# Will this change to a Trainium2 kernel pass its check?

The kernel runs 3 model parts in a row (ditl, santa, persimmon) on the 8 cores of one Trainium2 chip. It is written with Tile and Bass and kept as a source tree under src/, which a build step joins into one file. The check builds it, runs it in the instruction-level simulator with the race detector on, and compares the outputs with a reference. The source before the change passes.

## The change

~~~diff
--- a/src/common/consts.py
+++ b/src/common/consts.py
@@ -6,17 +6,17 @@
 FAR_BELOW = -(2.0**100)
 MEANS = (8, 16)
 TABLE = (
-    ("ident", (P, P), BF16, "start", "s.down.2", 85280),
-    ("ident_f32", (P, P), F32, "start", "p.attn", 159264),
-    ("ones", (P, P), BF16, "start", "s.attn.a", 158240),
-    ("mask_qk", (P, P), BF16, "d.mod", "s.attn.a", 144160),
-    ("mask_kq", (P, P), BF16, "d.mod", "s.attn.a", 121376),
-    ("centred_8", (P, 8, 48), F32, "d.out.a", "d.fin.b", 101408),
-    ("square_8", (P, 8, 48), BF16, "d.out.a", "d.fin.b", 95008),
+    ("ident", (P, P), BF16, "start", "s.down.2", 88352),
+    ("ident_f32", (P, P), F32, "start", "p.attn", 190240),
+    ("ones", (P, P), BF16, "start", "s.attn.a", 121376),
+    ("mask_qk", (P, P), BF16, "d.mod", "s.attn.a", 145952),
+    ("mask_kq", (P, P), BF16, "d.mod", "s.attn.a", 144160),
+    ("centred_8", (P, 8, 48), F32, "d.out.a", "d.fin.b", 117792),
+    ("square_8", (P, 8, 48), BF16, "d.out.a", "d.fin.b", 103200),
     ("centred_16", (P, 16, 48), F32, "s.out.a", "p.qkv", 139808),
     ("square_16", (P, 16, 48), BF16, "s.out.a", "p.qkv", 6144),
-    ("mean_8", (P, P), BF16, "start", "d.fin.b", 94752),
-    ("mean_16", (P, P), BF16, "start", "p.qkv", 202944),
+    ("mean_8", (P, P), BF16, "start", "d.fin.b", 102944),
+    ("mean_16", (P, P), BF16, "start", "p.qkv", 186912),
 )
 def regions():
     return [Region(*row) for row in TABLE]
--- a/src/common/pace.py
+++ b/src/common/pace.py
@@ -1,5 +1,7 @@
 from dataclasses import dataclass, field
 HOP = 0.06
+LOW = {"second": 0.6, "first": 1.0}
+STAGES = ("shift", "second", "first", "third")
 def dve_max(columns):
     return 0.16 + columns / 960
 def act_exp(columns):
@@ -27,6 +29,17 @@
             "third": lambda: self.weighted.get(u),
         }[stage]()
         return None if needs is None else max(self.pe, needs)
+    def choose(self, filler):
+        starts = {s: at for s in STAGES if (at := self.ready(s)) is not None}
+        now = [s for s in starts if starts[s] <= self.pe + 0.05]
+        ahead = {"second": self.act - self.pe, "first": self.dve - self.pe}
+        hungry = [s for s in now if s == "shift" or s in LOW and ahead[s] < LOW[s]]
+        for stage in (*hungry, *(s for s in now if s == "third")):
+            return stage, starts[stage]
+        if filler or not starts:
+            return "filler", self.pe
+        stage = min(starts, key=starts.get)
+        return stage, starts[stage]
     def take(self, stage, us, start):
         u, i = self.at[stage]
         self.pe = start + us
--- a/src/ditl/plan.py
+++ b/src/ditl/plan.py
@@ -3,7 +3,7 @@
 from src.common.geometry import P
 TABLE = (
     ("d_rows", (P, 128), BF16, "start", "start", 49120),
-    ("d_cols", (P, 32), F32, "start", "d.out.c", 6912),
+    ("d_cols", (P, 32), F32, "start", "d.out.c", 6144),
     ("d_cond", (8, 128), BF16, "start", "start", 49376),
     ("d_silu", (P, 8), BF16, "start", "start", 7552),
     ("d_mod_rows", (48, 128), F32, "start", "d.mod", 24000),
@@ -11,63 +11,63 @@
     ("d_mod_own", (6, 128), F32, "start", "start", 7040),
     ("d_mod", (P, 8, 6), F32, "d.mod", "d.fin.b", 119584),
     ("d_mod_bf", (P, 48), BF16, "d.mod", "d.mod", 28640),
-    ("d_gain", (P, 16), F32, "d.mod", "d.out.c", 7296),
+    ("d_gain", (P, 16), F32, "d.mod", "d.out.c", 7040),
     ("d_bias", (P, 8), F32, "d.mod", "d.down.b", 119776),
     ("d_pick", (P, 16), BF16, "start", "d.mod", 24512),
-    ("d_xf", (P, 8, 128), F32, "d.mod", "d.fin.b", 115488),
-    ("d_h1", (P, 8, 1024), BF16, "start", "d.attn.a", 95008),
+    ("d_xf", (P, 8, 128), F32, "d.mod", "d.fin.b", 94752),
+    ("d_h1", (P, 8, 1024), BF16, "start", "d.attn.a", 103200),
     ("d_w_mod", (P, 8, 768), BF16, "start", "start", 24544),
     ("d_w_qkv", (P, 8, 3, 128), BF16, "start", "d.attn.a", 138016),
-    ("d_w_o", (P, 8, 1024), BF16, "d.mod", "d.out.c", 169504),
-    ("d_w_up", (P, 8, 512), BF16, "d.mod", "d.down.b", 144416),
+    ("d_w_o", (P, 8, 1024), BF16, "d.mod", "d.out.c", 166944),
+    ("d_w_up", (P, 8, 512), BF16, "d.mod", "d.down.b", 146208),
     ("d_w_down", (P, 4, 1024), BF16, "d.mod", "d.down.b", 74016),
-    ("d_q0", (P, 1024), BF16, "d.mod", "d.attn.a", 154656),
-    ("d_q1", (P, 1024), BF16, "d.mod", "d.out.a", 111392),
-    ("d_k0", (P, 1024), BF16, "d.mod", "d.attn.a", 185888),
-    ("d_k1", (P, 1024), BF16, "d.mod", "d.out.a", 152608),
-    ("d_v", (P, 8, 2, 65), BF16, "d.mod", "d.out.a", 91680),
+    ("d_q0", (P, 1024), BF16, "d.mod", "d.attn.a", 156448),
+    ("d_q1", (P, 1024), BF16, "d.mod", "d.out.a", 84288),
+    ("d_k0", (P, 1024), BF16, "d.mod", "d.attn.a", 158496),
+    ("d_k1", (P, 1024), BF16, "d.mod", "d.out.a", 154400),
+    ("d_v", (P, 8, 2, 65), BF16, "d.mod", "d.out.a", 82208),
     ("d_x_a", (P, 3, 1024), BF16, "start", "d.mod", 7616),
     ("d_xn_a", (P, 3, 1024), BF16, "start", "start", 36832),
-    ("d_mixed_a", (48, 8, 128), BF16, "start", "d.out.a", 113440),
-    ("d_xr_a", (P, 8, 48), BF16, "d.out.a", "d.out.a", 97312),
-    ("d_ht_a", (P, 8, 48), BF16, "d.out.a", "d.out.b", 93760),
-    ("d_h_a", (P, 8, 8, 48), BF16, "start", "d.out.c", 768),
-    ("d_hid_a", (P, 4, 384), BF16, "d.attn.c", "d.down.a", 97312),
-    ("d_part_a", (P, 8, 8, 48), BF16, "d.down.a", "d.fin.a", 174368),
-    ("d_parts_a", (P, 8, 8, 48), BF16, "d.out.b", "d.fin.a", 109088),
+    ("d_mixed_a", (48, 8, 128), BF16, "start", "d.out.a", 100896),
+    ("d_xr_a", (P, 8, 48), BF16, "d.out.a", "d.out.a", 103968),
+    ("d_ht_a", (P, 8, 48), BF16, "d.out.a", "d.out.b", 87104),
+    ("d_h_a", (P, 8, 8, 48), BF16, "start", "d.out.c", 0),
+    ("d_hid_a", (P, 4, 384), BF16, "d.attn.c", "d.down.a", 98848),
+    ("d_part_a", (P, 8, 8, 48), BF16, "d.down.a", "d.fin.a", 168992),
+    ("d_parts_a", (P, 8, 8, 48), BF16, "d.out.b", "d.fin.a", 111648),
     ("d_y_a", (P, 8, 48), BF16, "d.fin.a", "s.up.a", 158496),
     ("d_x_b", (P, 3, 1024), BF16, "start", "d.mod", 13760),
     ("d_xn_b", (P, 3, 1024), BF16, "start", "start", 42976),
-    ("d_mixed_b", (48, 8, 128), BF16, "start", "d.out.b", 82976),
-    ("d_xr_b", (P, 8, 48), BF16, "d.out.b", "d.out.b", 92448),
-    ("d_ht_b", (P, 8, 48), BF16, "d.out.b", "d.out.c", 91680),
-    ("d_h_b", (P, 8, 8, 48), BF16, "start", "d.down.a", 193728),
-    ("d_hid_b", (P, 4, 384), BF16, "d.down.a", "d.fin.a", 169536),
+    ("d_mixed_b", (48, 8, 128), BF16, "start", "d.out.b", 98848),
+    ("d_xr_b", (P, 8, 48), BF16, "d.out.b", "d.out.b", 82976),
+    ("d_ht_b", (P, 8, 48), BF16, "d.out.b", "d.out.c", 82208),
+    ("d_h_b", (P, 8, 8, 48), BF16, "start", "d.down.a", 193824),
+    ("d_hid_b", (P, 4, 384), BF16, "d.down.a", "d.fin.a", 177920),
     ("d_part_b", (P, 8, 8, 48), BF16, "d.down.a", "d.down.b", 88608),
-    ("d_parts_b", (P, 8, 8, 48), BF16, "d.out.b", "d.fin.b", 102944),
-    ("d_y_b", (P, 8, 48), BF16, "d.fin.b", "s.up.a", 77792),
+    ("d_parts_b", (P, 8, 8, 48), BF16, "d.out.b", "d.fin.b", 103968),
+    ("d_y_b", (P, 8, 48), BF16, "d.fin.b", "s.up.a", 79360),
     ("d_x_c", (P, 2, 1024), BF16, "start", "d.mod", 19904),
     ("d_xn_c", (P, 2, 1024), BF16, "d.mod", "d.mod", 24544),
-    ("d_mixed_c", (32, 8, 128), BF16, "start", "d.out.c", 165920),
+    ("d_mixed_c", (32, 8, 128), BF16, "start", "d.out.c", 183328),
     ("d_xr_c", (P, 8, 32), BF16, "d.out.c", "d.out.c", 82976),
     ("d_ht_c", (P, 8, 32), BF16, "d.out.c", "d.fin.a", 119808),
-    ("d_h_c", (P, 8, 8, 32), BF16, "d.out.b", "d.down.b", 152608),
-    ("d_hid_c", (P, 4, 256), BF16, "d.fin.a", "d.down.b", 180512),
-    ("d_part_c", (P, 8, 8, 32), BF16, "d.down.b", "s.attn.a", 126240),
-    ("d_parts_c", (P, 8, 8, 32), BF16, "d.fin.a", "d.fin.b", 97312),
-    ("d_y_c", (P, 8, 32), BF16, "d.fin.b", "s.up.b", 81696),
+    ("d_h_c", (P, 8, 8, 32), BF16, "d.out.b", "d.down.b", 154400),
+    ("d_hid_c", (P, 4, 256), BF16, "d.fin.a", "d.down.b", 175136),
+    ("d_part_c", (P, 8, 8, 32), BF16, "d.down.b", "s.attn.a", 130848),
+    ("d_parts_c", (P, 8, 8, 32), BF16, "d.fin.a", "d.fin.b", 98848),
+    ("d_y_c", (P, 8, 32), BF16, "d.fin.b", "s.up.b", 80128),
     ("d_yrows0", (48, 1024), BF16, "s.up.a", "s.up.b", 9248),
     ("d_yrows1", (48, 1024), BF16, "s.up.a", "s.up.a", 11296),
-    ("d_every0", (P, 3, 1024), BF16, "s.out.b", "s.up.b", 15872),
-    ("d_every1", (P, 3, 1024), BF16, "s.out.b", "s.up.b", 22016),
-    ("d_every2", (P, 2, 1024), BF16, "s.out.b", "s.down.5", 28416),
-    ("d_mrow0", (P, 3, 128), BF16, "start", "d.out.c", 73248),
-    ("d_mrow1", (P, 3, 128), BF16, "start", "d.out.c", 0),
-    ("d_v_bias", (P, 128), BF16, "d.mod", "d.attn.a", 82208),
-    ("d_mt", (P, 8, 48), BF16, "d.out.a", "d.out.c", 82208),
-    ("d_gated", (P, 8, 48), F32, "d.out.a", "d.fin.b", 95776),
-    ("d_w0", (P, 8, 384), BF16, "start", "d.out.b", 85536),
-    ("d_w1", (P, 8, 384), BF16, "start", "d.out.b", 159776),
+    ("d_every0", (P, 3, 1024), BF16, "s.out.b", "s.up.b", 63680),
+    ("d_every1", (P, 3, 1024), BF16, "s.out.b", "s.up.b", 49344),
+    ("d_every2", (P, 2, 1024), BF16, "s.out.b", "s.down.5", 59584),
+    ("d_mrow0", (P, 3, 128), BF16, "start", "d.out.c", 6272),
+    ("d_mrow1", (P, 3, 128), BF16, "start", "d.out.c", 73248),
+    ("d_v_bias", (P, 128), BF16, "d.mod", "d.attn.a", 86336),
+    ("d_mt", (P, 8, 48), BF16, "d.out.a", "d.out.c", 86336),
+    ("d_gated", (P, 8, 48), F32, "d.out.a", "d.fin.b", 110112),
+    ("d_w0", (P, 8, 384), BF16, "start", "d.out.b", 88608),
+    ("d_w1", (P, 8, 384), BF16, "start", "d.out.b", 160800),
 )
 def regions():
     return [Region(*row) for row in TABLE]
--- a/src/persimmon/plan.py
+++ b/src/persimmon/plan.py
@@ -2,46 +2,46 @@
 from src.common.env import BF16, F32
 from src.common.geometry import P
 TABLE = (
-    ("p_rows", (P, 128), BF16, "d.mod", "d.down.a", 7040),
-    ("p_cols", (P, 34), F32, "d.down.a", "p.attn", 190496),
-    ("p_keys0", (P, 6, 2, 128), BF16, "d.down.a", "p.attn", 184352),
+    ("p_rows", (P, 128), BF16, "d.mod", "d.down.a", 7360),
+    ("p_cols", (P, 34), F32, "d.down.a", "p.attn", 199968),
+    ("p_keys0", (P, 6, 2, 128), BF16, "d.down.a", "p.attn", 200128),
     ("p_keys1", (P, 6, 2, 128), BF16, "d.down.a", "p.attn", 3072),
-    ("p_keys2", (P, 6, 2, 128), BF16, "d.down.a", "p.attn", 85536),
+    ("p_keys2", (P, 6, 2, 128), BF16, "d.down.a", "p.attn", 85280),
     ("p_keys3", (P, 6, 2, 128), BF16, "d.down.a", "p.attn", 82208),
-    ("p_keys4", (P, 6, 2, 128), BF16, "d.down.a", "p.attn", 187424),
-    ("p_keys5", (P, 6, 2, 128), BF16, "d.down.a", "p.attn", 199872),
-    ("p_keys6", (P, 6, 2, 128), BF16, "d.down.a", "p.attn", 190656),
+    ("p_keys4", (P, 6, 2, 128), BF16, "d.down.a", "p.attn", 190752),
+    ("p_keys5", (P, 6, 2, 128), BF16, "d.down.a", "p.attn", 183840),
+    ("p_keys6", (P, 6, 2, 128), BF16, "d.down.a", "p.attn", 187168),
     ("p_keys7", (P, 6, 2, 128), BF16, "d.down.a", "p.attn", 0),
     ("p_v_past", (P, 48, 4, 64), BF16, "p.qkv", "p.attn", 108064),
-    ("p_w_qkv", (P, 16, 3, 256), BF16, "s.out.b", "p.qkv", 159776),
+    ("p_w_qkv", (P, 16, 3, 256), BF16, "s.out.b", "p.qkv", 159264),
     ("p_w_o", (P, 16, 256), BF16, "s.up.b", "s.down.2", 146976),
-    ("p_b_qkv", (48, 3, 256), BF16, "s.out.b", "p.qkv", 73696),
-    ("p_turn", (48, 2, 16), BF16, "s.out.b", "p.qkv", 81632),
-    ("p_gains", (48, 2, 64), BF16, "s.out.b", "p.qkv", 75232),
-    ("p_pick_row", (P, 64), BF16, "s.out.b", "p.attn", 69376),
-    ("p_pick_head", (P, 128), BF16, "s.out.b", "p.attn", 28160),
-    ("p_y1", (P, 16, 16), BF16, "s.down.5", "p.attn", 25792),
-    ("p_y1_all", (P, 8, 16, 16), BF16, "s.up.b", "p.qkv", 32512),
-    ("p_x", (P, 16, 48), BF16, "p.qkv", "p.qkv", 30464),
-    ("p_x_own", (P, 2, 48), BF16, "p.qkv", "s.down.2", 25600),
+    ("p_b_qkv", (48, 3, 256), BF16, "s.out.b", "p.qkv", 80640),
+    ("p_turn", (48, 2, 16), BF16, "s.out.b", "p.qkv", 16512),
+    ("p_gains", (48, 2, 64), BF16, "s.out.b", "p.qkv", 15872),
+    ("p_pick_row", (P, 64), BF16, "s.out.b", "p.attn", 16384),
+    ("p_pick_head", (P, 128), BF16, "s.out.b", "p.attn", 16128),
+    ("p_y1", (P, 16, 16), BF16, "s.down.5", "p.attn", 67776),
+    ("p_y1_all", (P, 8, 16, 16), BF16, "s.up.b", "p.qkv", 55488),
+    ("p_x", (P, 16, 48), BF16, "p.qkv", "p.qkv", 59584),
+    ("p_x_own", (P, 2, 48), BF16, "p.qkv", "s.down.2", 61632),
     ("p_xn", (P, 16, 48), BF16, "p.qkv", "p.qkv", 155680),
     ("p_h", (P, 16, 48), BF16, "p.qkv", "p.qkv", 157216),
-    ("p_qkv", (48, 3, 4, 64), F32, "p.qkv", "p.qkv", 15872),
-    ("p_sq", (48, 2, 4, 64), F32, "p.qkv", "p.qkv", 28416),
-    ("p_qk", (48, 2, 256), BF16, "p.qkv", "p.attn", 26304),
-    ("p_v_rows", (48, 256), BF16, "p.qkv", "p.attn", 27328),
+    ("p_qkv", (48, 3, 4, 64), F32, "p.qkv", "p.qkv", 49344),
+    ("p_sq", (48, 2, 4, 64), F32, "p.qkv", "p.qkv", 52416),
+    ("p_qk", (48, 2, 256), BF16, "p.qkv", "p.attn", 68288),
+    ("p_v_rows", (48, 256), BF16, "p.qkv", "p.attn", 69312),
     ("p_q_pairs", (P, 2, 2, 64), BF16, "p.qkv", "p.attn", 155168),
-    ("p_v_cols", (P, 2, 48), BF16, "p.attn", "p.attn", 27872),
+    ("p_v_cols", (P, 2, 48), BF16, "p.attn", "p.attn", 15872),
     ("p_s_cols", (P, 2, 2, 64), F32, "p.qkv", "p.attn", 132640),
-    ("p_s_new", (P, 2), F32, "p.qkv", "p.attn", 27840),
+    ("p_s_new", (P, 2), F32, "p.qkv", "p.attn", 63360),
     ("p_w_rows", (P, 2, 128), BF16, "p.attn", "p.attn", 6336),
     ("p_w_cols", (P, 2, 2, 64), BF16, "p.attn", "p.attn", 6848),
     ("p_new_diag", (P, 2, 64), BF16, "p.attn", "p.attn", 7360),
     ("p_mix", (P, 2, 48), BF16, "p.attn", "s.down.2", 6144),
-    ("p_mix_all", (P, 8, 2, 48), BF16, "p.qkv", "s.down.2", 24064),
+    ("p_mix_all", (P, 8, 2, 48), BF16, "p.qkv", "s.down.2", 61824),
     ("p_y", (P, 2, 48), BF16, "s.down.2", "s.down.2", 4608),
     ("p_yrows", (48, 256), BF16, "s.down.2", "s.down.2", 4096),
-    ("p_every", (48, 8, 256), BF16, "p.attn", "s.down.2", 32512),
+    ("p_every", (48, 8, 256), BF16, "p.attn", "s.down.2", 78016),
 )
 def regions():
     return [Region(*row) for row in TABLE]
--- a/src/santa/plan.py
+++ b/src/santa/plan.py
@@ -2,63 +2,63 @@
 from src.common.env import BF16, F32
 from src.common.geometry import P
 TABLE = (
-    ("s_rows", (P, 128), BF16, "d.mod", "d.down.a", 7360),
-    ("s_cols", (P, 108), F32, "d.down.a", "s.out.b", 73248),
-    ("s_vec_bf", (P, 108), BF16, "d.down.a", "s.out.a", 174144),
+    ("s_rows", (P, 128), BF16, "d.mod", "d.down.a", 7104),
+    ("s_cols", (P, 108), F32, "d.down.a", "s.out.b", 73280),
+    ("s_vec_bf", (P, 108), BF16, "d.down.a", "s.out.a", 177696),
     ("s_w_in", (P, 16, 4, 128), BF16, "d.mod", "d.down.a", 121632),
-    ("s_w_one", (P, 8, 4, 128), BF16, "d.down.a", "s.attn.a", 159776),
-    ("s_bias", (P, 4), F32, "d.down.a", "s.attn.a", 169504),
+    ("s_w_one", (P, 8, 4, 128), BF16, "d.down.a", "s.attn.a", 160800),
+    ("s_bias", (P, 4), F32, "d.down.a", "s.attn.a", 73248),
     ("s_up_bias", (P, 8), F32, "s.out.a", "s.up.b", 7680),
     ("s_w_o", (P, 16, 2048), BF16, "d.attn.a", "s.out.a", 7712),
     ("s_w_up", (P, 16, 1024), BF16, "s.attn.a", "s.up.b", 88608),
-    ("s_w_down", (P, 8, 2048), BF16, "s.out.b", "p.out", 36608),
-    ("s_k", (P, 768), BF16, "d.fin.a", "s.attn.a", 130336),
+    ("s_w_down", (P, 8, 2048), BF16, "s.out.b", "p.out", 16576),
+    ("s_k", (P, 768), BF16, "d.fin.a", "s.attn.a", 136480),
     ("s_v", (P, 6, 130), BF16, "d.fin.a", "s.attn.a", 6144),
-    ("s_q", (P, 2, 768), BF16, "d.fin.a", "s.attn.a", 121632),
-    ("s_xf", (P, 16, 96), F32, "d.fin.a", "s.down.2", 193728),
-    ("s_y", (P, 16, 96), BF16, "s.down.5", "s.down.2", 100896),
+    ("s_q", (P, 2, 768), BF16, "d.fin.a", "s.attn.a", 127776),
+    ("s_xf", (P, 16, 96), F32, "d.fin.a", "s.down.2", 193824),
+    ("s_y", (P, 16, 96), BF16, "s.down.5", "s.down.2", 104992),
     ("s_kv_own_a", (48, 2, 128), BF16, "d.fin.a", "d.fin.b", 120320),
-    ("s_kv_in_a", (P, 3, 2, 128), BF16, "d.out.b", "s.attn.a", 167968),
-    ("s_n1_a", (P, 8, 48), BF16, "d.fin.a", "d.down.b", 156704),
+    ("s_kv_in_a", (P, 3, 2, 128), BF16, "d.out.b", "s.attn.a", 159264),
+    ("s_n1_a", (P, 8, 48), BF16, "d.fin.a", "d.down.b", 144416),
     ("s_h1_a", (P, 8, 8, 48), BF16, "d.out.b", "s.attn.a", 138016),
-    ("s_mixed_a", (48, 8, 256), BF16, "d.fin.b", "s.out.a", 73696),
+    ("s_mixed_a", (48, 8, 256), BF16, "d.fin.b", "s.out.a", 73728),
     ("s_xr_a", (P, 16, 48), BF16, "s.out.a", "s.out.a", 135200),
     ("s_ht_a", (P, 16, 48), BF16, "s.out.a", "s.attn.b", 133664),
-    ("s_h_a", (P, 8, 16, 48), BF16, "d.fin.b", "s.up.a", 145952),
+    ("s_h_a", (P, 8, 16, 48), BF16, "d.fin.b", "s.up.a", 146208),
     ("s_hid_a", (P, 8, 384), BF16, "s.out.b", "p.out", 133664),
-    ("s_yrows0", (48, 2048), BF16, "p.attn", "s.down.2", 28416),
-    ("s_kv_own_b", (48, 2, 128), BF16, "d.fin.b", "s.out.a", 183840),
-    ("s_kv_in_b", (P, 3, 2, 128), BF16, "d.fin.a", "s.attn.a", 124704),
-    ("s_n1_b", (P, 8, 48), BF16, "d.fin.b", "s.out.a", 183072),
-    ("s_h1_b", (P, 8, 8, 48), BF16, "d.fin.a", "s.attn.a", 131872),
-    ("s_mixed_b", (48, 8, 256), BF16, "d.fin.b", "s.out.a", 178976),
+    ("s_yrows0", (48, 2048), BF16, "p.attn", "s.down.2", 73920),
+    ("s_kv_own_b", (48, 2, 128), BF16, "d.fin.b", "s.out.a", 183296),
+    ("s_kv_in_b", (P, 3, 2, 128), BF16, "d.fin.a", "s.attn.a", 134944),
+    ("s_n1_b", (P, 8, 48), BF16, "d.fin.b", "s.out.a", 182528),
+    ("s_h1_b", (P, 8, 8, 48), BF16, "d.fin.a", "s.attn.a", 121632),
+    ("s_mixed_b", (48, 8, 256), BF16, "d.fin.b", "s.out.a", 168992),
     ("s_xr_b", (P, 16, 48), BF16, "s.out.a", "s.out.b", 142880),
     ("s_ht_b", (P, 16, 48), BF16, "s.out.b", "s.up.b", 7712),
     ("s_h_b", (P, 8, 16, 48), BF16, "s.out.a", "s.up.b", 121376),
-    ("s_hid_b", (P, 8, 384), BF16, "s.up.b", "p.qkv", 75488),
+    ("s_hid_b", (P, 8, 384), BF16, "s.up.b", "p.qkv", 73920),
     ("s_yrows2", (16, 2048), BF16, "s.down.2", "end", 0),
     ("s_yrows1", (48, 2048), BF16, "s.down.2", "end", 6336),
     ("s_part_0", (P, 8, 16, 16), BF16, "s.down.5", "p.out", 7680),
-    ("s_part_1", (P, 8, 16, 16), BF16, "s.down.5", "s.down.2", 103968),
-    ("s_mrow0", (P, 3, 256), BF16, "d.fin.b", "s.up.a", 78560),
+    ("s_part_1", (P, 8, 16, 16), BF16, "s.down.5", "s.down.2", 63680),
+    ("s_mrow0", (P, 3, 256), BF16, "d.fin.b", "s.up.a", 77824),
     ("s_mrow1", (P, 3, 256), BF16, "d.fin.b", "s.up.a", 144416),
     ("s_kv_bias", (P, 2, 128), BF16, "d.fin.a", "d.fin.b", 120832),
     ("s_mt", (P, 16, 48), BF16, "s.out.a", "s.out.a", 136736),
-    ("s_parts_0", (P, 8, 16, 16), BF16, "s.up.b", "p.attn", 69504),
-    ("s_parts_1", (P, 8, 16, 16), BF16, "p.qkv", "s.down.2", 19968),
-    ("s_parts_2", (P, 8, 16, 16), BF16, "p.attn", "s.down.2", 11776),
+    ("s_parts_0", (P, 8, 16, 16), BF16, "s.up.b", "p.attn", 69824),
+    ("s_parts_1", (P, 8, 16, 16), BF16, "p.qkv", "s.down.2", 100896),
+    ("s_parts_2", (P, 8, 16, 16), BF16, "p.attn", "s.down.2", 57536),
     ("s_parts_3", (P, 8, 16, 16), BF16, "s.up.b", "p.qkv", 11776),
     ("s_parts_4", (P, 8, 16, 16), BF16, "s.up.b", "p.qkv", 142880),
     ("s_parts_5", (P, 8, 16, 16), BF16, "s.up.b", "s.down.5", 155168),
     ("s_every_3", (P, 3, 2048), BF16, "p.qkv", "p.out", 88608),
-    ("s_every_0", (P, 2, 2048), BF16, "p.attn", "end", 73600),
-    ("s_every_2", (P, 1, 2048), BF16, "p.attn", "end", 15872),
-    ("s_folding", (P, 512), F32, "d.down.a", "d.down.a", 180512),
+    ("s_every_0", (P, 2, 2048), BF16, "p.attn", "end", 49344),
+    ("s_every_2", (P, 1, 2048), BF16, "p.attn", "end", 11776),
+    ("s_folding", (P, 512), F32, "d.down.a", "d.down.a", 175136),
     ("s_probe", (1, 1), BF16, "s.out.b", "s.out.b", 9248),
-    ("s_w0", (P, 6, 384), BF16, "d.fin.b", "s.attn.b", 174368),
-    ("s_w1", (P, 6, 384), BF16, "d.fin.b", "s.attn.b", 169536),
-    ("s_diag0", (P, 3, 128), BF16, "d.fin.b", "s.attn.b", 80864),
-    ("s_diag1", (P, 3, 128), BF16, "d.fin.b", "s.attn.b", 80096),
+    ("s_w0", (P, 6, 384), BF16, "d.fin.b", "s.attn.b", 173088),
+    ("s_w1", (P, 6, 384), BF16, "d.fin.b", "s.attn.b", 177920),
+    ("s_diag0", (P, 3, 128), BF16, "d.fin.b", "s.attn.b", 81408),
+    ("s_diag1", (P, 3, 128), BF16, "d.fin.b", "s.attn.b", 80640),
 )
 def regions():
     return [Region(*row) for row in TABLE]
~~~

## Review

The diff moves many offsets in four TABLE lists of Region rows and adds a method choose to src/common/pace.py. The first question, taken from the diff's Region(*row) lines, is where Region is defined, who consumes regions(), and whether choose, LOW or STAGES has a caller.

~~~text
$ grep -rnE 'Region|regions\(|\.choose\(|\bLOW\b|STAGES|def choose|Pace\(|\.arena|Arena' src
src/ditl/plan.py:1:from src.common.arena import Region
src/ditl/plan.py:72:def regions():
src/ditl/plan.py:73:    return [Region(*row) for row in TABLE]
src/main.py:3:from src.common.arena import Arena
src/main.py:19:        arena = Arena(tc, stack, schedule.regions(), schedule.STAGES)
src/schedule.py:14:STAGES = (
src/schedule.py:18:def regions():
src/schedule.py:19:    return consts.regions() + d_regions() + s_regions() + p_regions()
src/schedule.py:47:            env.arena.enter(stage)
src/schedule.py:50:    assert not env.arena.strays, "\n".join(sorted(env.arena.strays))
src/common/arena.py:8:class Region:
src/common/arena.py:29:class Arena:
src/common/arena.py:53:        self.arena, self.firsts, self.name, self.turn = arena, firsts, name, 0
src/common/arena.py:57:        return self.arena.bank(first, shape, dtype, self.name)
src/common/arena.py:60:        self.arena, self.names, self.turn = arena, names, 0
src/common/arena.py:62:        r = self.arena.regions[self.names[self.turn % len(self.names)]]
src/common/arena.py:63:        self.arena.check(r.name)
src/common/arena.py:65:        return self.arena.sbuf.tile(list(shape or r.shape), dtype or r.dtype, name=r.name, offset=r.at)
src/common/consts.py:3:from src.common.arena import Region
src/common/consts.py:21:def regions():
src/common/consts.py:22:    return [Region(*row) for row in TABLE]
src/common/env.py:24:        self.live[name] = self.arena.take(name)
src/common/env.py:27:        self.arena.check(name)
src/common/attention.py:74:    pace = Pace(
src/common/exchange.py:11:        tiles = {name: self.env.arena.take(name) for name in self.groups[self.at]}
src/santa/plan.py:1:from src.common.arena import Region
src/santa/plan.py:63:def regions():
src/santa/plan.py:64:    return [Region(*row) for row in TABLE]
src/persimmon/plan.py:1:from src.common.arena import Region
src/persimmon/plan.py:46:def regions():
src/persimmon/plan.py:47:    return [Region(*row) for row in TABLE]
src/build.py:3:The modules import each other as usual, by full path: "from src.common.arena import place", "from src.common import arena".
src/program.py:1:from src.common.arena import Banks, Slots
src/program.py:13:        self.env, arena = env, env.arena
~~~

The grep shows STAGES at src/schedule.py:14, read by src/main.py:19, Region at src/common/arena.py:8, and no line calling choose. The diff adds a second STAGES in src/common/pace.py, so a flat join could let one replace the other. How does src/build.py treat two modules with the same top-level name?

~~~text
$ cat -n src/build.py | sed -n '1,75p'
1	"""Joins the modules under src/ into the graded kernel file: python src/build.py [output file].
2	
3	The modules import each other as usual, by full path: "from src.common.arena import place", "from src.common import arena".
4	The walk starts at src/main.py. In the joined file each module's top-level names get the module's path as a prefix, so two
5	modules may use the same name. Not supported: "import *", imports of src modules inside a function, look-ups of a
6	module's names by string (globals(), getattr on a module), assignments to another module's names.
7	"""
8	import ast
9	import json
10	import sys
11	from pathlib import Path
12	
13	SRC = Path(__file__).resolve().parent
14	NAME = (SRC / "NAME").read_text().strip()
15	FUNCS = (ast.FunctionDef, ast.AsyncFunctionDef, ast.Lambda)
16	COMPS = (ast.ListComp, ast.SetComp, ast.DictComp, ast.GeneratorExp)
17	
18	
19	def path_of(module):
20	    return SRC.parent / (module.replace(".", "/") + ".py")
21	
22	
23	def bound(nodes):
24	    """Names that these statements bind in their own scope."""
25	    out, todo = set(), list(nodes)
26	    while todo:
27	        n = todo.pop()
28	        if isinstance(n, (ast.FunctionDef, ast.AsyncFunctionDef, ast.ClassDef)):
29	            out.add(n.name)
30	        elif isinstance(n, (ast.Import, ast.ImportFrom)):
31	            out |= {(a.asname or a.name).split(".")[0] for a in n.names}
32	        elif isinstance(n, COMPS):
33	            todo += [x for x in ast.walk(n) if isinstance(x, ast.NamedExpr)]
34	        elif not isinstance(n, ast.Lambda):
35	            if isinstance(n, ast.Name) and not isinstance(n.ctx, ast.Load):
36	                out.add(n.id)
37	            if isinstance(n, (ast.ExceptHandler, ast.MatchAs, ast.MatchStar)) and n.name:
38	                out.add(n.name)
39	            todo += ast.iter_child_nodes(n)
40	    return out
41	
42	
43	class Module:
44	    def __init__(self, name):
45	        self.name, self.text = name, path_of(name).read_text()
46	        self.tree = ast.parse(self.text, str(path_of(name)))
47	        self.prefix = "" if name == "src.main" else name.removeprefix("src.").replace(".", "_") + "__"
48	        self.names, self.modules, self.drop, self.edits, self.strong, self.futures = {}, {}, [], [], set(), []
49	        for n in ast.walk(self.tree):
50	            ours = isinstance(n, ast.ImportFrom) and (n.level or (n.module or "").split(".")[0] == "src")
51	            ours = ours or isinstance(n, ast.Import) and any(a.name.split(".")[0] == "src" for a in n.names)
52	            if ours and (n not in self.tree.body or getattr(n, "level", 0)):
53	                sys.exit(f"{path_of(name)}:{n.lineno}: import src modules at the top of the file, by full path")
54	            if ours:
55	                self.drop.append(n)
56	                for a in n.names:
57	                    if isinstance(n, ast.Import):
58	                        if not a.asname:
59	                            sys.exit(f"{path_of(name)}:{n.lineno}: write 'import {a.name} as x'")
60	                        self.modules[a.asname] = a.name
61	                    elif path_of(f"{n.module}.{a.name}").exists():
62	                        self.modules[a.asname or a.name] = f"{n.module}.{a.name}"
63	                    else:
64	                        self.names[a.asname or a.name] = (n.module, a.name, n.lineno)
65	            elif isinstance(n, ast.ImportFrom) and n.module == "__future__":
66	                self.drop.append(n)
67	        self.own = bound(n for n in self.tree.body if n not in self.drop)
68	        self.imports = list(dict.fromkeys([m for m, _, _ in self.names.values()] + list(self.modules.values())))
69	
70	    def resolve(self, name, at):
71	        if name in self.own:
72	            return self.name, self.prefix + name
73	        if name not in self.names:
74	            sys.exit(f"{at}: {self.name} has no name {name}")
75	        module, there, line = self.names[name]
~~~

src/build.py lines 4-5 and 47 give the names of each module but src.main a path prefix, so the two STAGES do not meet. The grep pointed to src/common/arena.py for Region and Arena. What does that file do with the offsets and stage spans of the tables: does it test overlap and range, and what orders reuse of bytes?

~~~text
$ cat -n src/common/arena.py | sed -n '1,70p'
1	from dataclasses import dataclass
2	from concourse import bass, mybir
3	SBUF_BYTES = 200 * 1024
4	BANK_BYTES = 2048
5	BANKS = 8
6	ALIGN = 32
7	@dataclass(frozen=True)
8	class Region:
9	    name: str
10	    shape: tuple
11	    dtype: object
12	    first: str
13	    last: str
14	    at: int
15	    @property
16	    def bytes(self):
17	        n = mybir.dt.size(self.dtype)
18	        for extent in self.shape[1:]:
19	            n *= extent
20	        return -(-n // ALIGN) * ALIGN
21	def check_plan(regions, stages):
22	    when, placed = {s: i for i, s in enumerate(stages)}, []
23	    for r in regions:
24	        lo, hi, end = when[r.first], when[r.last], r.at + r.bytes
25	        assert lo <= hi and end <= SBUF_BYTES, r
26	        for other, a, b, x, y in placed:
27	            assert other != r.name and not (a < end and r.at < b and x <= hi and lo <= y), f"{r.name} meets {other}"
28	        placed.append((r.name, r.at, end, lo, hi))
29	class Arena:
30	    def __init__(self, tc, stack, regions, stages):
31	        self.regions = {r.name: r for r in regions}
32	        check_plan(regions, stages)
33	        self.when, self.now = {s: i for i, s in enumerate(stages)}, 0
34	        self.strays = set()
35	        self.sbuf = stack.enter_context(tc.tile_pool(name="arena", bufs=1))
36	        self.psum = stack.enter_context(tc.tile_pool(name="banks", bufs=1, space=bass.MemoryType.PSUM))
37	    def enter(self, stage):
38	        assert self.when[stage] >= self.now, f"{stage} comes too late"
39	        self.now = self.when[stage]
40	    def check(self, name):
41	        r = self.regions[name]
42	        if not self.when[r.first] <= self.now <= self.when[r.last]:
43	            stage = next(s for s, i in self.when.items() if i == self.now)
44	            self.strays.add(f"{name} lives {r.first}..{r.last}, used in {stage}")
45	    def take(self, name):
46	        self.check(name)
47	        r = self.regions[name]
48	        return self.sbuf.tile(list(r.shape), r.dtype, name=name, offset=r.at)
49	    def bank(self, first, shape, dtype, name):
50	        return self.psum.tile(shape, dtype, name=name, offset=first * BANK_BYTES)
51	class Banks:
52	    def __init__(self, arena, firsts, name):
53	        self.arena, self.firsts, self.name, self.turn = arena, firsts, name, 0
54	    def next(self, shape, dtype=mybir.dt.float32):
55	        first = self.firsts[self.turn % len(self.firsts)]
56	        self.turn += 1
57	        return self.arena.bank(first, shape, dtype, self.name)
58	class Slots:
59	    def __init__(self, arena, names):
60	        self.arena, self.names, self.turn = arena, names, 0
61	    def next(self, shape=None, dtype=None):
62	        r = self.arena.regions[self.names[self.turn % len(self.names)]]
63	        self.arena.check(r.name)
64	        self.turn += 1
65	        return self.arena.sbuf.tile(list(shape or r.shape), dtype or r.dtype, name=r.name, offset=r.at)
~~~

The first grep showed src/schedule.py:14 holding STAGES, line 19 joining the four region lists, and lines 47 and 50 entering stages and asserting on strays. What is the stage order, and which phase of work runs in which stage, against which the changed spans must be compared?

~~~text
$ cat -n src/schedule.py | sed -n '1,60p'
1	from concourse import mybir
2	from src.common import consts
3	from src.common.loom import Loom
4	from src.common.warm import warmer
5	from src.ditl import run as ditl
6	from src.ditl.plan import regions as d_regions
7	from src.persimmon import run as persimmon
8	from src.persimmon.plan import regions as p_regions
9	from src.program import Program
10	from src.santa import run as santa
11	from src.santa.config import DOWN_ORDER
12	from src.santa.plan import regions as s_regions
13	ORDERED = {getattr(mybir.EngineType, name) for name in ("PE", "Activation", "DVE", "Pool", "SP")}
14	STAGES = (
15	    "start", "d.mod", "d.attn.a", "d.out.a", "d.attn.b", "d.out.b", "d.attn.c", "d.out.c", "d.down.a", "d.fin.a", "d.down.b",
16	    "d.fin.b", "s.attn.a", "s.out.a", "s.attn.b", "s.out.b", "s.up.a", "s.up.b", "s.down.5", "p.qkv", "p.attn", "p.out", "s.down.2", "end",
17	)
18	def regions():
19	    return consts.regions() + d_regions() + s_regions() + p_regions()
20	def steps(p):
21	    loom = p.env.loom
22	    yield "start", lambda: ditl.load_first(p)
23	    yield "start", lambda: ditl.first_norm(p)
24	    yield "d.mod", lambda: ditl.modulate(p)
25	    for name in "abc":
26	        yield f"d.attn.{name}", lambda: ditl.attention(p, name)
27	        yield f"d.out.{name}", lambda: ditl.output(p, name)
28	    yield "d.down.a", lambda: ditl.plan_mlp(p)
29	    for name in "ab":
30	        yield f"d.down.{name}", lambda: loom.wait(f"d.down.{name}", 8)
31	        yield f"d.fin.{name}", lambda: santa.enter(p, name)
32	    for name in "ab":
33	        yield f"s.attn.{name}", lambda: santa.attention(p, name)
34	        yield f"s.out.{name}", lambda: santa.output(p, name)
35	    for name in "ab":
36	        yield f"s.up.{name}", lambda: santa.up(p, name)
37	    yield "s.down.5", lambda: santa.first_down(p)
38	    yield "p.qkv", lambda: persimmon.rows(p)
39	    yield "p.attn", lambda: persimmon.attention(p)
40	    yield "p.out", lambda: loom.until(f"s.down.{DOWN_ORDER[-1]}")
41	    yield "s.down.2", lambda: santa.last_down(p)
42	def run(env, stack):
43	    program = Program(env, stack)
44	    env.loom = Loom(env.nc, warmer(env, program.roles["pv"]))
45	    with env.tc.manual_schedule(engines=ORDERED):
46	        for stage, step in steps(program):
47	            env.arena.enter(stage)
48	            with env.nc.named_scope(stage):
49	                step()
50	    assert not env.arena.strays, "\n".join(sorted(env.arena.strays))
~~~

src/common/arena.py:21-28 asserts no two regions share bytes and stages, and lines 45-48 place tiles by offset. src/schedule.py:14-17 gives the stage order. Line 11 of src/common/exchange.py takes whole groups of tiles. Who writes those tiles, and what makes a peer's write wait for the earlier tenant of the bytes on the receiving core?

~~~text
$ cat -n src/common/exchange.py | sed -n '1,80p'
1	EVERY_CORE = [list(range(8))]
2	STREAMS = 2
3	class Traffic:
4	    def __init__(self, env, groups):
5	        self.env, self.groups, self.at, self.open = env, groups, -1, {}
6	        self._open_next()
7	    def _open_next(self):
8	        self.at += 1
9	        if self.at == len(self.groups):
10	            return
11	        tiles = {name: self.env.arena.take(name) for name in self.groups[self.at]}
12	        outs, stream = [tile[:] for tile in tiles.values()], self.at % STREAMS
13	        self.guard = self.env.tc.collective(replica_groups=EVERY_CORE, shared_outs=outs, sems=len(tiles), stream=stream)
14	        self.handle = self.guard.__enter__()
15	        self.open = dict(zip(tiles, zip(tiles.values(), self.handle.sems)))
16	    def send(self, name, view, src, sizes, **form):
17	        assert name in self.open, f"{name} is sent, but open are {[*self.open]}"
18	        dst, arrived = self.open.pop(name)
19	        self.env.live[name] = dst
20	        inc = self.handle.remote_dma_broadcast_einops(view(dst) if view else dst[:], src, remote_sem=arrived, sizes=sizes or None, **form)
21	        self.handle.wait_inc(arrived, inc, acquire=[dst[:]])
22	        if not self.open:
23	            self.guard.__exit__(None, None, None)
24	            self._open_next()
25	def gather(env, name, src, pattern, view=None, **sizes):
26	    env.traffic.send(name, view, src, sizes, repeat=pattern)
27	def scatter(env, name, src, pattern="R p S f -> S p R f", view=None, **sizes):
28	    env.traffic.send(name, view, src, sizes, rearrange=pattern)
29	def _flat(ap):
30	    return ap.rearrange("p r k t -> p r (k t)")
31	def gather_columns(env, name, own):
32	    gather(env, name, own.rearrange("p k t -> p (k t)"), "R p f -> S p R f", view=lambda tile: _flat(tile[:]))
33	def scatter_columns(env, name, send):
34	    scatter(env, name, _flat(send), view=lambda tile: _flat(tile[:]))
~~~

src/common/exchange.py:7-14 takes a whole group when the previous group's last tile is sent (22-24), before its first send; peers write there. Where is each group formed, and where are tiles taken, so that a use could outlast the row's span?

~~~text
$ grep -rnE 'Traffic\(|Slots\(|\.live\b|\.take\(|def (get|use|take|drop|put|tile|new)|GROUPS|ORDER\b|traffic|_parts_a|"d_every|"s_kv_in|"p_y1_all' src
src/ditl/first.py:5:from src.ditl.config import EPS, GROUPS, K, MINE, WIDTH
src/ditl/first.py:10:    nc.gpsimd.tensor_copy(env.take("d_pick")[:], mine)
src/ditl/first.py:12:    nc, x, xn, n = env.nc, env[f"d_x_{g.name}"], env.take(f"d_xn_{g.name}"), len(g.tiles)
src/ditl/first.py:27:    xf, pick = env.take("d_xf"), env["d_pick"]
src/ditl/first.py:31:            for g in GROUPS:
src/ditl/config.py:13:GROUPS = (Group((0, 1, 2), "a"), Group((3, 4, 5), "b"), Group((6, 7), "c"))
src/ditl/mlp.py:9:    env.take(f"d_hid_{g.name}")
src/ditl/mlp.py:18:    env.take(f"d_part_{g.name}")
src/ditl/mlp.py:26:    n, parts, x, y = g.own, env[f"d_parts_{g.name}"], env["d_xf"][:, :, g.mine], env.take(f"d_y_{g.name}")
src/ditl/mlp.py:32:    rows, every = env.take(f"d_yrows{i % 2}")[: g.own, :], f"d_every{i}"
src/ditl/plan.py:37:    ("d_parts_a", (P, 8, 8, 48), BF16, "d.out.b", "d.fin.a", 109088),
src/ditl/plan.py:61:    ("d_every0", (P, 3, 1024), BF16, "s.out.b", "s.up.b", 15872),
src/ditl/plan.py:62:    ("d_every1", (P, 3, 1024), BF16, "s.out.b", "s.up.b", 22016),
src/ditl/plan.py:63:    ("d_every2", (P, 2, 1024), BF16, "s.out.b", "s.down.5", 28416),
src/ditl/run.py:13:from src.ditl.config import GROUPS as D_GROUPS
src/ditl/run.py:19:from src.traffic import GROUPS as EXCHANGES
src/ditl/run.py:22:    env.stream, env.traffic = Stream(env), Traffic(env, EXCHANGES)
src/ditl/run.py:23:    env.take("d_h1")
src/ditl/run.py:24:    d_load.rows(env, D_GROUPS[0], env.nc.scalar)
src/ditl/run.py:29:    d_load.rows(env, D_GROUPS[1])
src/ditl/run.py:31:    d_load.rows(env, D_GROUPS[2])
src/ditl/run.py:36:    a, b, _ = D_GROUPS
src/ditl/run.py:48:    a, b, c = D_GROUPS
src/ditl/run.py:52:    bias, w, w_up = env.take("d_bias"), env["d_w_qkv"], env["d_w_up"]
src/ditl/attend.py:5:from src.ditl.config import ATTENTION, GROUPS, HEAD, HEADS, K, TILES
src/ditl/attend.py:12:        env.take(name)
src/ditl/attend.py:18:    nc.vector.tensor_scalar(env.take("d_v_bias")[:], env["ident"][:], env["d_bias"][:, 2:3], None, ALU.mult)
src/ditl/attend.py:51:    for g in GROUPS:
src/ditl/attend.py:55:    fillers += [(("first", 2 + 2 * i), queries_or_keys(env, roles["chain"], g, 0)) for i, g in enumerate(GROUPS[1:])]
src/ditl/load.py:6:    x = env.take(f"d_x_{g.name}")
src/ditl/load.py:9:    cond = env.take("d_cond")
src/ditl/load.py:12:    env.nc.sync.dma_start(out=env.take("d_b_mod")[:], in_=env.ins["ditl_b_mod"].rearrange("(m p) -> m p", p=P))
src/ditl/load.py:14:    env.stream.columns(env.take("d_w_mod"), _by_k(env, "w_mod"), 768)
src/ditl/load.py:16:    w = env.take("d_w_qkv")
src/ditl/load.py:20:        env.stream.columns(env.take(f"d_{name}"), _by_k(env, name))
src/ditl/out.py:9:    mixed, w, x = env.take("d_mt")[:, :, : g.own], env["d_w_o"], env["d_xf"][:, :, g.mine]
src/ditl/out.py:15:    env.nc.scalar.copy(env.take(f"d_xr_{g.name}")[:], x)
src/ditl/out.py:17:    own = env.take(f"d_ht_{g.name}")
src/ditl/modulation.py:11:    cond, silu = env["d_cond"], env.take("d_silu")
src/ditl/modulation.py:26:    env.live["d_mod_acc"] = acc
(136 lines in all)
~~~

The grep of regions pointed to src/common/env.py:24-27, where take and check are called. How does the environment hand a tile to its users, and is the stage span tested at each use or at the taking alone?

~~~text
$ cat -n src/common/env.py | sed -n '1,60p'
1	from dataclasses import dataclass, field
2	from concourse import mybir
3	F32 = mybir.dt.float32
4	BF16 = mybir.dt.bfloat16
5	ACT = mybir.ActivationFunctionType
6	ALU = mybir.AluOpType
7	@dataclass
8	class Env:
9	    tc: object
10	    ins: dict
11	    outs: list
12	    arena: object
13	    stream: object = None
14	    loom: object = None
15	    traffic: object = None
16	    consts: dict = field(default_factory=dict)
17	    live: dict = field(default_factory=dict)
18	    @property
19	    def nc(self):
20	        return self.tc.nc
21	    def fill(self, us):
22	        self.loom.fill(us)
23	    def take(self, name):
24	        self.live[name] = self.arena.take(name)
25	        return self.live[name]
26	    def __getitem__(self, name):
27	        self.arena.check(name)
28	        return self.live[name]
~~~

Earlier lines name src/traffic.py as the source of the exchange groups (src/ditl/run.py:19,22), and src/common/env.py:26-28 tests the stage at each lookup. They did not show the groups themselves or every Slots line. Which tiles open together, and after which send does each changed destination open?

~~~text
$ cat -n src/traffic.py | sed -n '1,60p'
1	GROUPS = (
2	    ("d_mod_rows",),
3	    ("d_mixed_a", "d_mixed_b", "d_mixed_c", "d_h_a", "d_h_b"),
4	    ("d_h_c", "d_parts_a", "d_parts_b", "s_h1_a", "s_kv_in_a"),
5	    ("d_parts_c", "s_h1_b", "s_kv_in_b"),
6	    ("s_mixed_a", "s_mixed_b", "s_h_a"),
7	    ("s_h_b",),
8	    ("d_every0", "d_every1", "d_every2"),
9	    ("s_parts_5", "p_y1_all", "s_parts_3", "s_parts_4", "s_parts_0"),
10	    ("s_every_3", "p_mix_all", "s_parts_1"),
11	    ("s_parts_2", "p_every", "s_every_0", "s_every_2"),
12	)
~~~

The Slots construction lines and the row at line 10 of src/ditl/plan.py, which the diff leaves out, are still unread; src/ditl/load.py:12 takes d_b_mod. Which row is that, and which src/common files take tiles through Slots?

~~~text
$ grep -rnE '"d_b_mod", \(|Slots\(|slots|_own_b"|\[f?"(s_n1|s_h1|s_mixed|d_hid|d_part|d_h|s_w|s_kv_own|s_kv_in)_|s_w_down|"s_xf"|until\(|p_keys|p_w_qkv' src
src/ditl/mlp.py:10:    hid, h, w = lambda: env[f"d_hid_{g.name}"], lambda: env[f"d_h_{g.name}"], lambda: env["d_w_up"]
src/ditl/mlp.py:19:    weight, act = lambda k, m: env["d_w_down"][:, k, m * P : (m + 1) * P], lambda k: env[f"d_hid_{g.name}"][:, k, :]
src/ditl/mlp.py:22:        copy(env[f"d_part_{g.name}"][:, :, m, :], ps[:].rearrange("p (r t) -> p r t", r=CORES))
src/ditl/mlp.py:24:    exchange.scatter_columns(env, f"d_parts_{g.name}", env[f"d_part_{g.name}"][:])
src/ditl/plan.py:10:    ("d_b_mod", (6, 128), BF16, "start", "start", 49632),
src/ditl/run.py:95:        loom.later("p.keys", p_attend.flip_keys(env, work, c))
src/schedule.py:40:    yield "p.out", lambda: loom.until(f"s.down.{DOWN_ORDER[-1]}")
src/common/pace.py:15:    slots: dict = field(default_factory=lambda: {"first": [0.0, 0.0], "second": [0.0, 0.0]})
src/common/pace.py:24:            "first": lambda: self.slots["first"][0],
src/common/pace.py:26:            "second": lambda: None if u not in self.shifted or u - 2 not in self.blended else max(self.shifted[u], self.slots["second"][0]),
src/common/pace.py:35:            self.slots["first"] = self.slots["first"][1:] + [self.dve]
src/common/pace.py:44:            self.slots["second"] = self.slots["second"][1:] + [self.act]
src/common/loom.py:34:    def until(self, mark):
src/common/loom.py:39:        self.until(mark)
src/common/attention.py:72:def pipeline(env, cfg, roles, pool, slots, units, fillers):
src/common/attention.py:80:        "first": lambda u: maxima(env, cfg, roles["s1"], pool, u), "shift": lambda u: _shift(env, slots, u),
src/common/attention.py:108:def _shift(env, slots, u):
src/common/attention.py:109:    u.w = slots.next()
src/common/attention.py:124:def diagonal_shift(env, banks, slots):
src/common/attention.py:126:        nc, diag = env.nc, slots.next()
src/santa/mlp.py:11:    hid, h, w, n = lambda: env[f"s_hid_{g.name}"], lambda: env[f"s_h_{g.name}"], lambda: env["s_w_up"], len(g.tiles)
src/santa/mlp.py:26:            pair = lambda k: (env["s_w_down"][:, k, col : col + P], env[f"s_hid_{g.name}"][:, k, at : at + P])
src/santa/mlp.py:34:    x, y, parts = env["s_xf"][:, :, at], env["s_y"][:, :, at], env[f"s_parts_{j}"]
src/santa/project.py:12:    nc, n, x, y = env.nc, g.own, env["s_xf"], env[f"d_y_{g.name}"]
src/santa/project.py:18:    nc, n, own, w = env.nc, len(g.tiles), env[f"s_n1_{g.name}"], env["s_w_one"]
src/santa/project.py:28:    n, kv_in = len(g.tiles), env[f"s_kv_in_{g.name}"]
src/santa/project.py:40:    weight = lambda k, m: env["s_w_one"][:, k, m, :]
src/santa/project.py:44:    yield from features_by_tokens(env, banks, weight, HALF, range(HEADS), lambda k: env[f"s_h1_{g.name}"][:, :, k, :], g.cols, evacuate)
src/santa/plan.py:14:    ("s_w_down", (P, 8, 2048), BF16, "s.out.b", "p.out", 36608),
src/santa/plan.py:18:    ("s_xf", (P, 16, 96), F32, "d.fin.a", "s.down.2", 193728),
src/santa/plan.py:30:    ("s_kv_own_b", (48, 2, 128), BF16, "d.fin.b", "s.out.a", 183840),
src/santa/fold.py:21:    weight = lambda k, m: env["s_w_in"][:, k, m, :]
src/santa/fold.py:27:        w, one = env["s_w_in"], env["s_w_one"]
src/santa/fold.py:35:    weight = lambda k, m: env["s_w_up"][:, k, m * P : (m + 1) * P]
src/santa/run.py:18:        for tile in ("s_k", "s_v", "s_q", "s_xf"):
src/santa/run.py:29:        loom.until("d.down.c")
src/santa/run.py:40:            loom.later("p.keys", p_attend.flip_keys(env, roles["work"], c))
src/santa/run.py:45:        loom.until("s.o.b")
src/santa/run.py:55:        loom.until("s.o.b")
src/santa/run.py:73:    loom.until(f"s.up.{name}")
(62 lines in all)
~~~

src/traffic.py:1-12 lists ten groups. d_b_mod spans 49632 to 49888 in stage start (6x128 BF16, src/ditl/plan.py:10) and meets no changed row. Slot tiles escape lookups: src/common/attention.py:109 holds u.w. When are slot tiles last used, and does the pipeline use anything of Pace that the diff alters?

~~~text
$ cat -n src/common/attention.py | sed -n '70,145p'
70	    nc.vector.reciprocal(share[:], ps[:, :, cfg.width])
71	    nc.vector.tensor_mul(u.out(), ps[:, :, : cfg.width], share[:].unsqueeze(2).to_broadcast([P, n, cfg.width]))
72	def pipeline(env, cfg, roles, pool, slots, units, fillers):
73	    n = len(units)
74	    pace = Pace(
75	        rows={i: [cfg.seen(j) for j in u.tiles] for i, u in enumerate(units)},
76	        second={i: [P * sum(not cfg.causal or j >= kt for j in u.tiles) for kt in range(cfg.seen(u.tiles[-1]) // P)] for i, u in enumerate(units)},
77	        n=n,
78	    )
79	    stages = {
80	        "first": lambda u: maxima(env, cfg, roles["s1"], pool, u), "shift": lambda u: _shift(env, slots, u),
81	        "third": lambda u: blend(env, cfg, roles["pv"], pool, u.w, u), "second": lambda u: weights(env, cfg, roles["s2"], u.w, u),
82	    }
83	    streams, fillers = {}, list(fillers)
84	    while pace.at["third"][0] < n:
85	        starts = {s: pace.ready(s) for s in stages}
86	        start, stage = min((at, k, s) for k, (s, at) in enumerate(starts.items()) if at is not None)[::2]
87	        u, i = pace.at[stage]
88	        due = any(deadline == (stage, u) for deadline, _ in fillers) and i == 0
89	        if fillers and (due or start > pace.pe + 0.15):
90	            piece = next(fillers[0][1], None)
91	            if piece is None:
92	                fillers.pop(0)
93	            else:
94	                pace.pe += piece
95	                yield piece
96	            continue
97	        if i == 0:
98	            streams[stage] = stages[stage](units[u])
99	        piece = next(streams[stage])
100	        yield piece
101	        if pace.take(stage, piece, start):
102	            for extra in streams[stage]:
103	                yield extra
104	            if stage == "third":
105	                yield from units[u].after() if units[u].after else ()
106	                if units[u].mark:
107	                    yield units[u].mark
108	def _shift(env, slots, u):
109	    u.w = slots.next()
110	    u.add = u.shift(env, u)
111	    yield 0.3
112	def send_rows(env, rows, name, n):
113	    exchange.scatter(env, name, rows, "R (S i) t f -> S (t i) R f", t=n)
114	def turn_rows(env, banks, out, mixed, n):
115	    blocks = mixed.shape[1]
116	    for b in range(0, blocks, 8):
117	        ps = banks.next([P, 8, n], BF16)
118	        for i in range(8):
119	            env.nc.tensor.transpose(ps[:, i, :], mixed[:, b + i, :], env["ident"][:n, :n])
120	        yield 0.0
121	        copy = env.nc.scalar.copy if b else env.nc.vector.tensor_copy
122	        copy(out[:, b : b + 8, :], ps[:])
123	        yield cost(8, n)
124	def diagonal_shift(env, banks, slots):
125	    def shift(env, u):
126	        nc, diag = env.nc, slots.next()
127	        for t in range(len(u.tiles)):
128	            nc.vector.tensor_scalar(diag[:, t, :], env["ident"][:], u.top[:, t : t + 1], None, ALU.mult)
129	        def add(ps, lo, cols, stop):
130	            rhs = diag[:, lo // P : (lo + cols) // P, :].rearrange("p t q -> p (t q)")
131	            nc.tensor.matmul(ps[:], lhsT=env["ones"][:], rhs=rhs, start=False, stop=stop)
132	        return add
133	    return shift
134	def row_shift(env, banks):
135	    def shift(env, u):
136	        nc, n = env.nc, len(u.tiles)
137	        ps = banks.next([1, n * P])
138	        for t in range(n):
139	            nc.tensor.matmul(ps[:, t * P : (t + 1) * P], lhsT=u.top[:, t : t + 1], rhs=env["ident"][:], start=True, stop=True)
140	        nc.scalar.copy(u.row(), ps[:])
141	        return None
142	    return shift
~~~

src/common/exchange.py:13-23 leaves the protection of reused bytes to tc.collective, shared_outs, wait_inc and the exit of the guard. Where does the library define these, so that the wait for the earlier tenant of a newly placed destination can be found?

~~~text
$ grep -rnE 'def collective|shared_outs|def wait_inc|def remote_dma_broadcast_einops|offset: int|def tile\(' lib/concourse
(library or docs, not printed)
~~~

src/common/attention.py:84-107 calls pace.ready and pace.take alone; lines 126-131 read diag beside env["ones"], which the row ones ends at s.attn.a. Last use of u.w was not shown. The library grep pointed to lib/concourse/tile_rust.pyi:111-128 and 695. What do the documents say orders a shared_outs tile after the previous tenant of its bytes on all cores?

~~~text
$ grep -rnE 'shared_outs|wait_slots|offset=|overlapp|same bytes|(release|tenant|previous|earlier).*(tile|slot)|collective.*(ready|barrier|wait|release)' docs
(library or docs, not printed)
~~~

The documents put the wait on Tile: where tiles placed with offset= overlap, Tile holds back the first write to one until the last use of those written before it on the same bytes (02-tile.md:48); on pool reuse, line 87 wants the signal that allows other cores' writes to list the tile, in its release= or in shared_outs; and an SBUF offset is a multiple of 32 unless the pool.tile call passes align_bytes (61). How the collective's entry is queued was not shown. No shared bytes with shared stages were found; the top end is p_keys0, 200128+3072=203200, below 204800. Does the check pass with the new plan?

## Verdict

1. The change moves offsets, leaves spans, shapes and types alone, and adds choose, LOW and STAGES to pace.py. src/build.py:47 prefixes names, so STAGES does not collide. The first grep found no .choose( line; attention.py:85 and 101 use ready and take.
2. Shared bytes: arena.py:21-28 rejects rows meeting in bytes and stages, before and now. With schedule.py:14-17, tight borders hold: d_hid_a (98848-101920, from d.attn.c) follows d_mixed_b (to d.out.b); s_every_0 (49344-57536, from p.attn) follows p_y1_all (to p.qkv); s_h_b starts at 121376 after ones (to s.attn.a); p_keys0 ends at 203200 under 204800. d_b_mod (plan.py:10) is free too.
3. Peers' writes: exchange.py:11-14 takes each group as shared_outs; traffic.py fixes the groups. Spans are unchanged, so openings pass arena.py:40-44 as before. 02-tile.md:48 describes the waits where tiles with offset= overlap; line 87, on pool reuse, says where a tile that other cores write has to be listed.
4. Held tiles: d_mixed_b is the sharpest. Group 2 begins in d.out.b, so d_h_b was sent by then (traffic.py:3-4, exchange.py:22-24), likely after d_mixed_b was turned, before d_hid_a. diag is read beside env["ones"], ending at s.attn.a; p_b_qkv follows at s.out.b. The last use of u.w stays open.
5. Heaviest risk: a queue blocked at an opening. The library's entry code was not read, so this stays open.

Forecast: passes.

## The check

~~~text
tile_stack_ditl_santa_persimmon.py: 45 modules, 1889 lines
Relative error of output 0 in the simulator: 2.259e-03
Relative error of output 1 in the simulator: 4.502e-03
Relative error of output 2 in the simulator: 5.109e-03
1 passed
~~~

## What the pass rests on

The check passed, so no hazard fired; that does not show which guard held. src/common/exchange.py:13 lists every taken tile in shared_outs, which the documents (02-tile.md:87, on pool reuse) name, beside a signal's release=, as a place to list a tile that other cores write. What do the library's lines in lib/concourse/tile.py say of a destination left out of that list: is it refused, or left unordered?

~~~text
$ grep -rnE 'shared_outs|entry barrier|does not list|not listed' lib/concourse/tile.py
(library or docs, not printed)
~~~

lib/concourse/tile.py:980 and 1076 assert that a destination is declared in shared_outs, so dropping it would end in a refusal by name and say little of the layout. The layout's disjointness weighs more. What does docs 02-tile.md near line 48, which the earlier grep pointed to, say happens when a new tile is written on bytes of a tile that is read later?

~~~text
$ cat -n docs/trainium-docs/programming-models/02-tile.md | sed -n '44,70p'
(library or docs, not printed)
~~~

The layout row d_xf ends at 94752+4096=98848, where d_hid_a begins, and src/ditl/mlp.py:26 reads d_xf in the final step while lines 9-19 use d_hid_a before it. Who writes d_hid_a there, and does the reading of d_xf come behind the product of d_hid_a?

~~~text
$ cat -n src/ditl/mlp.py | sed -n '1,40p'
1	from src.common import exchange
2	from src.common.env import ACT
3	from src.common.flip import columns_to_rows
4	from src.common.geometry import CORES, P
5	from src.common.linear import add_blocks, features_by_tokens
6	from src.ditl import modulation
7	from src.ditl.config import K, M
8	def up(env, banks, line, g):
9	    env.take(f"d_hid_{g.name}")
10	    hid, h, w = lambda: env[f"d_hid_{g.name}"], lambda: env[f"d_h_{g.name}"], lambda: env["d_w_up"]
11	    for m in range(M):
12	        ps, bias = banks.next([P, g.cols]), env["d_bias"]
13	        def evacuate():
14	            return env.nc.scalar.activation(hid()[:, m, :], ps[:], ACT.Gelu_apprx_tanh, bias=bias[:, 3 + m : 4 + m])
15	        pair = lambda k: (w()[:, k, m * P : (m + 1) * P], h()[:, :, k, :])
16	        yield from line.product(ps, K, pair, g.cols, [w(), h()], [hid(), bias], "scalar", evacuate)
17	def down(env, banks, g):
18	    env.take(f"d_part_{g.name}")
19	    weight, act = lambda k, m: env["d_w_down"][:, k, m * P : (m + 1) * P], lambda k: env[f"d_hid_{g.name}"][:, k, :]
20	    def evacuate(m, ps):
21	        copy = env.nc.scalar.copy if m % 2 else env.nc.vector.tensor_copy
22	        copy(env[f"d_part_{g.name}"][:, :, m, :], ps[:].rearrange("p (r t) -> p r t", r=CORES))
23	    yield from features_by_tokens(env, banks, weight, M, range(K), act, g.cols, evacuate)
24	    exchange.scatter_columns(env, f"d_parts_{g.name}", env[f"d_part_{g.name}"][:])
25	def finish(env, banks, pool, g):
26	    n, parts, x, y = g.own, env[f"d_parts_{g.name}"], env["d_xf"][:, :, g.mine], env.take(f"d_y_{g.name}")
27	    ps = add_blocks(env, banks, parts[:].rearrange("p r k t -> p r (k t)"), K * n)
28	    env.fill(0.5)
29	    modulation.add_gated(env, y[:], x, ps[:].rearrange("p (k t) -> p k t", k=K), n, 5)
30	def write(env, banks, g, i):
31	    n, y = len(g.tiles), env[f"d_y_{g.name}"]
32	    rows, every = env.take(f"d_yrows{i % 2}")[: g.own, :], f"d_every{i}"
33	    ps = columns_to_rows(env, banks, lambda c: y[:, c, :], g.own, K)
34	    env.fill(0.5)
35	    env.nc.scalar.copy(rows, ps[:])
36	    exchange.gather(env, every, rows, "R (j i) n -> S (R i) j n", j=n)
37	    out = env.outs[0][g.first : g.first + g.cols, :].rearrange("(j p) n -> p j n", p=P)
38	    env.nc.gpsimd.dma_start(out=out, in_=env[every][:])
~~~

The documents say at 02-tile.md:48 that a tile placed with offset= gets its first write only after the last use of the tiles written before it on its bytes, and src/ditl/mlp.py:13-29 shows d_hid_a written by the activation engine, then read into d_part_a, then d_xf read in finish. Does the build end in a cycle of waits once d_hid_a takes the last 32 bytes of d_xf and the overlap test is off?

The safety rests on rows with shared stages holding disjoint bytes, which check_plan in src/common/arena.py tests. d_xf ends at 94752+4096=98848, exactly where d_hid_a starts. With d_hid_a at 98816 and check_plan off, the activation that first writes d_hid_a must wait for the last use of d_xf, which lies in a later finish (src/ditl/mlp.py:26-29). So the build should refuse with a deadlock.

~~~diff
--- a/src/common/arena.py
+++ b/src/common/arena.py
@@ -29,7 +29,7 @@
 class Arena:
     def __init__(self, tc, stack, regions, stages):
         self.regions = {r.name: r for r in regions}
-        check_plan(regions, stages)
+        assert regions and stages
         self.when, self.now = {s: i for i, s in enumerate(stages)}, 0
         self.strays = set()
         self.sbuf = stack.enter_context(tc.tile_pool(name="arena", bufs=1))
--- a/src/ditl/plan.py
+++ b/src/ditl/plan.py
@@ -32,7 +32,7 @@
     ("d_xr_a", (P, 8, 48), BF16, "d.out.a", "d.out.a", 103968),
     ("d_ht_a", (P, 8, 48), BF16, "d.out.a", "d.out.b", 87104),
     ("d_h_a", (P, 8, 8, 48), BF16, "start", "d.out.c", 0),
-    ("d_hid_a", (P, 4, 384), BF16, "d.attn.c", "d.down.a", 98848),
+    ("d_hid_a", (P, 4, 384), BF16, "d.attn.c", "d.down.a", 98816),
     ("d_part_a", (P, 8, 8, 48), BF16, "d.down.a", "d.fin.a", 168992),
     ("d_parts_a", (P, 8, 8, 48), BF16, "d.out.b", "d.fin.a", 111648),
     ("d_y_a", (P, 8, 48), BF16, "d.fin.a", "s.up.a", 158496),
~~~

Likely a deadlock at the build: Tile's scheduler should report tile slots or releases waiting on each other, likely naming d_hid_a and d_xf, and the eight cores should never run.

~~~text
tile_stack_ditl_santa_persimmon.py: 45 modules, 1889 lines
E   concourse.bass_interp.DeadlockException: Deadlock detected!
E   Tile p_keys1_1812 (needed by I-5870, InstRemoteWaitInc from src/common/stream.py:12) is waiting for a slot of tag 'offset=3072 bytes=3072 bufs=1 align_bytes=32' of pool 'arena' (bufs=1); live tiles on the bytes of that tag's free slots: d_h_a_299.
E   Tile d_hid_a_1625 (needed by I-1638, InstActivation from src/ditl/mlp.py:14) is waiting for a slot of tag 'offset=98816 bytes=3072 bufs=1 align_bytes=32' of pool 'arena' (bufs=1); live tiles on the bytes of that tag's free slots: d_xf_566.
E   If tiles on the same bytes must be live at the same time, give one of them other bytes, for example with offset= or a larger ring window.
Core 0 deadlocked waiting for tile slot p_keys1_1812 (space=SB, bytes=393216, tag=Some("offset=3072 bytes=3072 bufs=1 align_bytes=32_arena_95")) in I-5870
Core 0 deadlocked waiting for tile slot d_hid_a_1625 (space=SB, bytes=393216, tag=Some("offset=98816 bytes=3072 bufs=1 align_bytes=32_arena_95")) in I-1638
(cores stuck: [0]; every core's waits and its program are in check.log)
1 failed
~~~

## Why

The changed plan passed with d_xf ending at 94752+4096=98848, where d_hid_a begins; their rows share the stages d.attn.c to d.down.a, and check_plan in src/common/arena.py keeps such rows on separate bytes. With check_plan off and d_hid_a at 98816, Tile's scheduler stopped the build: the activation at src/ditl/mlp.py:14 waited for a slot whose bytes the live d_xf held. In that file finish takes d_xf together with d_parts_a, which down scatters from products of d_hid_a, so d_xf could not be released first. The message also lists p_keys1 waiting on d_h_a, two rows that patch left alone. The runs do not isolate the other moved rows or the order of peers' writes. To carry away: d_xf and d_hid_a held on separate bytes, and failed when sharing 32.

Read before the verdict: src/build.py:1-75, src/common/arena.py:1-70, src/schedule.py:1-60, src/common/exchange.py:1-80, src/common/env.py:1-60, src/traffic.py:1-60, src/common/attention.py:70-145.
